# Will this change to a Trainium2 kernel pass its check?

The kernel runs 3 model parts in a row (gemma, jetmoe, whisper) on the 8 cores of one Trainium2 chip. It is written with Tile and Bass and kept as a source tree under src/, which a build step joins into one file. The check builds it, runs it in the instruction-level simulator with the race detector on, and compares the outputs with a reference. The source before the change passes.

## The change

~~~diff
--- a/src/common/plan.py
+++ b/src/common/plan.py
@@ -67,8 +67,8 @@
     "temp": _on("temp", 0, 3584),
     "w_mid": _on("slot5", 0, 18432),
     "w_up": _on("slot7", 0, 18432),
-    "w_down": _on("slot3", 0, 18432),
-    "memT": _on("slot9", 0, 16384),
+    "w_down": _on("slot9", 0, 16384),
+    "memT": _on("slot3", 0, 18432),
     "kv": _on("routed", 0, 16384),
     "land": _on("slot0", 0, 16384),
     "small": _on("slot2", 0, 8192),
@@ -132,6 +132,7 @@
         "self_pT": 6,
         "self_mix": 5,
         "memT": (0, 1),
+        "kv_beside_sums": (4, 1),
         "kv": (2, 3, 4),
         "kv_last": (6, 7),
         "columns": (5, 6),
--- a/src/jetmoe/config.py
+++ b/src/jetmoe/config.py
@@ -43,7 +43,9 @@
     + [(r, 4, 10, 6) for r in range(10, 22, 4)]
 )
 COMPLETE = (7, 9, 12, 12)
-SEND_BEHIND = 2 * N_PIECES + COMPLETE[1]
+FIRST = COMPLETE[1] + 1
+URGENT = 2 * N_PIECES + FIRST
+SEND_BEHIND = URGENT - 1
 def input_shard_spec():
     return {
         "w_gate": (EIGHT, None, None),
--- a/src/jetmoe/down.py
+++ b/src/jetmoe/down.py
@@ -3,7 +3,7 @@
 from src.common.steps import critical, step
 from src.common.types import ACT, BF16, DVE, N_CORES, P, ts
 from src.jetmoe.config import (
-    COMPLETE, CUT_BANKS, DOWN, DOWN_BANKS, GROUPS, LAST, NF, N_BANKS, N_GROUPS, N_PIECES, PER_BANK, SEND_BEHIND, SUMS, TB,
+    COMPLETE, CUT_BANKS, DOWN, DOWN_BANKS, FIRST, GROUPS, LAST, NF, N_BANKS, N_GROUPS, N_PIECES, PER_BANK, SEND_BEHIND, SUMS, TB,
     TURN_BANKS, WIN, in_batch,
 )
 from src.jetmoe.routed import slots_matmul
@@ -68,7 +68,6 @@
     i, at = in_batch(g)
     src, dst = k.bank[TURN_BANKS[g][u]][:].bitcast(BF16)[:, 0:width], k.y_send[i][:, u, at : at + width]
     step(getattr(k.nc, name), [(p.turned[g], u + 1)], lambda: copy(k.nc, (DVE, ACT)[u], dst, src), p.rows[g])
-FIRST = COMPLETE[1] + 1
 SHARED_BEHIND = {n: n - 1 for n in range(1, TB + 1)}
 TURN_BEHIND = COMPLETE[0] + 2
 def piece_slots(k, first, end):
@@ -76,10 +75,11 @@
 def down_section(k, p):
     b = k.bank
     done = {
+        (p.summed, 1): piece_slots(k, 0, 2),
         (p.sent, TB): [k.s_send, k.hs_all, k.wsd],
         (p.rows[0], 2): [k.y_send[0], b[0], b[1]],
         (p.rows[1], 2): [k.y_send[1], b[2], b[3], b[6], b[7], k.yw, k.const.ident],
-        (p.full[1], 1): [b[4], b[5], k.hid, *piece_slots(k, 0, FIRST)],
+        (p.full[1], 1): [b[4], b[5], k.hid, *piece_slots(k, 2, FIRST)],
     }
     with critical(k, "down", done):
         for n in range(FIRST):
--- a/src/jetmoe/order.py
+++ b/src/jetmoe/order.py
@@ -94,12 +94,12 @@
     place_send(k)
 def rows(k):
     down_section(k, k.p)
-    k.map.free("sg", "hs_all")
+    k.map.free("sg", "hs_all", "slot3", "slot4")
     shared_rows_exchange(k)
     k.arrivals = [send_rows(k, i) for i in range(LAST)]
 def last_rows(k):
     last_rows_section(k, k.p)
-    k.map.free(*(f"slot{i}" for i in range(RING)), "routed")
+    k.map.free(*(f"slot{i}" for i in range(RING) if i not in (3, 4)), "routed")
     k.arrivals.append(send_rows(k, LAST))
 def collect_first(k):
     for i in range(LAST):
--- a/src/schedule.py
+++ b/src/schedule.py
@@ -6,7 +6,7 @@
 from src.gemma.plan import place_output
 from src.gemma.order_mlp import down_tile, end as end_gemma, first_units, last_share, other_units
 from src.jetmoe.combine import store, sum_batch
-from src.jetmoe.config import D as D_JETMOE, EARLY, LAST, OWN, RING, TB, batch_columns
+from src.jetmoe.config import D as D_JETMOE, EARLY, LAST, OWN, RING, TB, URGENT, batch_columns
 from src.jetmoe.loads import load_gates, load_ring, weight_pieces
 from src.jetmoe.order import (
     begin_start, collect_first, end, fall_back, first_part, fourth_part, gate_projection, gather, last_rows, last_sums,
@@ -16,12 +16,12 @@
 from src.jetmoe.plan import add_slots, place_gates, place_last_bank, place_ring
 from src.jetmoe.route import load_slots_in_use
 from src.whisper.config import D as D_WHISPER
-from src.whisper.loads import load_first, load_second
+from src.whisper.loads import load_first, load_keys, load_second
 from src.whisper.order import (
-    background, before_x, first_norm, first_residual, mix, mlp_half as whisper_mlp, queries, scores, second_residual,
+    before_x, first_keys, first_norm, first_residual, mix, mlp_half as whisper_mlp, queries, scores, second_residual,
     self_attention, spread_vectors,
 )
-from src.whisper.plan import open_exchange, place_first, place_late, place_middle, place_small, place_x
+from src.whisper.plan import open_exchange, place_first, place_keys, place_late, place_middle, place_small, place_x
 def early_pieces(j, end, after=None):
     first = len(j.ring.slots)
     add_slots(j, end)
@@ -79,7 +79,7 @@
     j.map.free("keep", "temp")
     place_x(w)
     gate_projection(j, w.x_landing)
-    load_ring(j, RING, None)
+    load_ring(j, RING, URGENT)
     up_projection(j)
 def jetmoe_to_whisper(j, w):
     def hand_on(k, i):
@@ -89,9 +89,13 @@
             to_everyone(k.ex, w.x_landing, slice(cols.start, cols.start + n), k.near[i][0:OWN:TB, 0, 0:n])
     rows(j)
     place_first(w)
+    place_keys(w)
+    load_keys(w)
+    load_ring(j, URGENT, None)
     load_first(w)
     w.warm = Warm(w, j.warm.zeros)
     before_x(w)
+    first_keys(w, [j.bank[b] for b in j.map.banks("turned")[0]])
     for i in range(LAST):
         sum_batch(j, i)
         hand_on(j, i)
@@ -102,7 +106,6 @@
     load_second(w, handed_on)
     open_exchange(w)
     collect_first(j)
-    background(w)
 def whisper(j, w):
     place_small(w)
     first_norm(w, lambda: last_sums(j))
--- a/src/whisper/cross_kv.py
+++ b/src/whisper/cross_kv.py
@@ -1,11 +1,19 @@
 from itertools import count
 from src.common.matmul import accumulate, affine, copy, turn
-from src.common.types import ACT, ALU, BF16, DVE, P, ts
+from src.common.types import ACT, ALU, BF16, DVE, F32, P, ts
 from src.whisper.config import HF, NF, NK
 from src.whisper.prologue import vector_units
+def borrowed(tiles):
+    def place(what, shape, dtype, turn):
+        bank, (p, *dims) = tiles[turn % len(tiles)][:], shape
+        bank = bank if dtype == F32 else bank.bitcast(dtype)
+        if len(dims) == 1:
+            return bank[0:p, 0 : dims[0]]
+        return bank[0:p, 0 : dims[0] * dims[1]].rearrange("p (a c) -> p a c", a=dims[0])
+    return place
 def transpose(k, f, half):
     def unit():
-        pt = k.map.bank("memT", [P, 5, P], BF16, turn=half)
+        pt = k.psum("memT", [P, 5, P], BF16, half)
         k.last = turn(k.nc, k.const.ident, [(pt[:, a, :], k.mem[f][:, 5 * half + a :: NK]) for a in range(5)])
         dst = k.memT[:, 5 * half : 5 * half + 5, ts(f, P)]
         return lambda: copy(k.nc, (DVE, ACT)[half], dst, pt[:])
@@ -60,9 +68,9 @@
 def reads(name, pending):
     return pending[0] == "T" and name[0] != "T" and pending[1] == name[1]
 def kv_units(k):
-    k.kv_banks, turns = "kv", count()
+    turns = count()
     def bank(shape):
-        return k.map.bank(k.kv_banks, shape, turn=next(turns))
+        return k.psum(k.kv_banks, shape, F32, next(turns))
     units = vector_units(k, bank)
     for f in range(NF):
         v = v_frames(k, f, bank)
--- a/src/whisper/loads.py
+++ b/src/whisper/loads.py
@@ -2,16 +2,19 @@
 from src.whisper.config import NK, NM
 def vectors(k):
     first = [(k.rowsA[n : n + 1], s) for n, s in enumerate(("g_a", "b_a"))]
-    first += [(k.b_qkv[:, n], "b_" + s) for n, s in enumerate("qkv")] + [(k.b_ck[:], "b_ck")]
+    first += [(k.b_qkv[:, n], "b_" + s) for n, s in enumerate("qkv")]
     norms = [(k.rowsB[n : n + 1], s) for n, s in enumerate(("g_c", "b_c", "g_m", "b_m"))]
     rest = [(k.rowsO[n : n + 1], s) for n, s in enumerate(("b_o", "b_co", "b_down"))]
     rest += [(k.b_cv[:], "b_cv"), (k.b_cq[:], "b_cq")]
-    groups = (([k.rowsA, k.b_qkv, k.b_ck], first), ([k.rowsB], norms), ([k.rowsO, k.b_cv, k.b_cq], rest))
+    groups = (([k.rowsA, k.b_qkv], first), ([k.rowsB], norms), ([k.rowsO, k.b_cv, k.b_cq], rest))
     return [Load(tiles, [(dst, as_row(k.ins[s])) for dst, s in rows]) for tiles, rows in groups]
 def halves(tiles, src):
     return [whole(tile, src[:, 5 * n : 5 * n + 5]) for n, tile in enumerate(tiles)]
 def mem(k, f):
     return whole(k.mem[f], by_tile(k.ins["mem"])[:, f])
+def load_keys(k):
+    keys = [mem(k, 0), *halves(k.w_ck, by_partition(k.ins["w_ck"])), *(mem(k, f) for f in (1, 2, 3))]
+    k.stream.section("whisper_keys", [whole(k.b_ck, as_row(k.ins["b_ck"])), *keys])
 def load_first(k):
     w_qkv = [whole(w, by_partition(k.ins["w_" + s])) for w, s in zip(k.w_qkv, "qkv")]
     k.stream.section("whisper_first", [*vectors(k), *w_qkv])
@@ -21,12 +24,9 @@
     full = Load([k.w_oO], [(k.w_oO[:, 0::2], wo[0:128]), (k.w_oO[:, 1::2], wo[192:320])])
     middle = Load([k.w_oC], [(k.w_oC[:].rearrange("p q c -> p (q c)"), mid)])
     up_bias = Load([k.b_up], [(k.b_up[:], as_row(k.ins["b_up"]))])
-    keys = [mem(k, 0), *halves(k.w_ck, by_partition(k.ins["w_ck"])), mem(k, 1), mem(k, 2)]
-    k.stream.section("whisper_second", [*keys, full, middle, mem(k, 3), up_bias], after=after, window=[(3, 3)])
-def middle_loads(k):
-    w_cq = whole(k.w_cq, by_partition(k.ins["w_cq"]))
-    groups = [mem(k, 4), w_cq, mem(k, 5)], halves(k.w_cv, by_partition(k.ins["w_cv"]))
-    return [[piece for load in group for piece in load.pieces] for group in groups]
+    loads = [mem(k, 4), full, middle, mem(k, 5), whole(k.w_cq, by_partition(k.ins["w_cq"]))]
+    values = halves(k.w_cv, by_partition(k.ins["w_cv"]))
+    k.stream.section("whisper_second", [*loads, *values, up_bias], after=after, window=[(3, 3)])
 def late_loads(k):
     ins = k.ins
     wco = ins["w_co"][:, :].rearrange("(i r) c -> r i c", r=320)
--- a/src/whisper/order.py
+++ b/src/whisper/order.py
@@ -7,9 +7,9 @@
     cross_mix, cross_norm, cross_out, cross_q, cross_q_tiles, cross_qc_tile, cross_scores, cross_softmax,
     cross_spread, cross_transpose, fold_cq, spread_cq, swap_cq,
 )
-from src.whisper.cross_kv import kv_units, reads, swap_k, swap_v
+from src.whisper.cross_kv import borrowed, kv_units, reads, swap_k, swap_v
 from src.whisper.layer_norm import ln1_normalize, ln1_transpose
-from src.whisper.loads import late_loads, middle_loads
+from src.whisper.loads import late_loads
 from src.whisper.mlp import (
     down, exchange_partials, final_residual, fold_up, gather_output, mlp, reduce_columns, store,
 )
@@ -25,16 +25,19 @@
 def spread_vectors(k):
     feature_columns(k, k.rowsA, k.lnA, k.map.bank("ln_rows", [P, NK, 2]))()
     qkv_bias(k)
-def background(k):
+def first_keys(k, banks):
+    k.kv_banks, k.psum = "kv_beside_sums", borrowed(banks)
     k.bg = Background(k, kv_units(k), reads)
-    k.late = late_loads(k)
-    k.middle = middle_loads(k)
+    k.bg.run("T00 T01 k_bias K00 T10 T11 K01 K10 K11")
+    k.bg.settle()
+    k.psum = k.map.bank
 def first_norm(k, meanwhile):
     ln1_normalize(k)
-    k.bg.run("T00 T01")
-    k.warm(3, 4)
+    k.bg.run("T20 T21")
+    k.bg.settle()
+    k.warm(2, 4)
     ln1_transpose(k)
-    meanwhile()
+    k.bg.run("K20 K21")
     out = residual_columns(k)
     project_qkv(k, 0)
     project_qkv(k, 1)
@@ -42,58 +45,58 @@
     evacuate_qk(k)
     swap_c(k)
     project_qkv(k, 2)
+    meanwhile()
+    k.kv_banks = "kv"
 def self_attention(k):
-    run = k.bg.run
+    run, k.bg.loads = k.bg.run, late_loads(k)
     self_transposes(k)
     self_scores(k, 0)
     self_scores(k, 1)
     evacuate_v(k)
-    run("k_bias K00a K01a")
-    k.warm(2, 0)
+    run("T30 T31 M0")
+    k.warm(1, 0)
     self_softmax(k, 0)
     self_softmax(k, 1)
     self_mix_transpose(k, (0, 1))
     k.warm(1, 0)
     self_mix_o(k)
     gather_mix_o(k)
-    run("K00b")
+    run("K30")
     self_transposes_c(k)
-    run("T10")
+    run("T40")
     self_scores(k, 2)
-    run("T11")
+    run("T41")
     self_softmax(k, 2)
-    run("K01b T20")
+    run("K31 T50")
     self_mix_transpose(k, (2,))
     k.warm(1, 4)
     self_mix_c(k)
     gather_mix_c(k)
     row_tables(k)
     clear_middle_head(k)
-    run("K10 K11 T21")
-    k.stream.behind(k.middle[0], k.last)
+    run("T51 M2 K40")
+    k.bg.settle()
+    swap_k(k, 0, 4)
 def first_residual(k):
     run = k.bg.run
-    run("M0 own K20")
+    run("own K41")
     k.res1 = residual(k, "residual", k.xb, 4, 0, "res1")
-    o_projection(k, lambda: run("K21 T30"), lambda: run("T31"))
-    k.stream.behind(k.middle[1], k.sums_sent)
+    o_projection(k, lambda: run("K50"), lambda: run("K51"))
 def queries(k):
     bg = k.bg
-    bg.run("norms K30")
-    bg.run("T40 K31")
+    bg.run("norms M4 v_bias")
+    bg.settle()
+    swap_k(k, 4, 6)
     fold_cq(k)
-    bg.loads += k.late
-    bg.run("T41 M2")
+    bg.run("V00 V01")
     spread_cq(k)
-    bg.run("K40")
-    swap_k(k, 0, 4)
-    bg.run("T50 T51 K41")
+    bg.run("V10")
     cross_q(k)
-    bg.run("K50 K51 M4 v_bias", load=False)
+    bg.run("V11", load=False)
     swap_cq(k)
     cross_q_tiles(k)
     bg.settle()
-    swap_k(k, 4, 6)
+    swap_v(k, 0, 2)
     k.kv_banks = "kv_last"
     k.res2 = residual(k, "residual2", k.x1f, 5, 2, "res2", more=6)
 def value(k, f, load=True):
@@ -101,9 +104,6 @@
     k.bg.settle()
     swap_v(k, f, f + 1)
 def scores(k):
-    k.bg.run("V00 V01 V10 V11")
-    k.bg.settle()
-    swap_v(k, 0, 2)
     cross_scores(k, 0)
     cross_qc_tile(k)
     cross_softmax(k, 0)
--- a/src/whisper/plan.py
+++ b/src/whisper/plan.py
@@ -34,6 +34,9 @@
     k.xn = m.tile("temp", "xn", [T, D])
     k.qk = m.tile("temp", "qk", [T, 2, CW])
     k.v = m.tile("temp", "v", [T, CW])
+def place_keys(k):
+    k.memT = k.map.tile("memT", "memT", [P, NK, HF])
+    k.kn = k.map.tile("memT", "kn", [P, 2 * HF])
 def place_middle(k):
     m = k.map
     k.mem += [m.tile("w_mid", f"mem{f}", [P, D]) for f in (4, 5)]
@@ -45,8 +48,6 @@
     k.b_up = m.tile("w_up", "b_up", [1, UP])
     k.w_down = m.tile("w_down", "w_down", [P, NM, D])
     k.P = [m.tile(region, f"P{j}", [120, 2 * HF]) for j, region in enumerate(("w_up", "w_down"))]
-    k.memT = m.tile("memT", "memT", [P, NK, HF])
-    k.kn = m.tile("kv", "kn", [P, 2 * HF])
     k.vn = m.tile("kv", "vn", [P, NF, 320])
     k.kco = m.tile("kv", "kco", [P, HF])
 def place_small(k):
~~~

## Review

The change moves memT to slot3 and w_down to slot9 and starts whisper's key work earlier. What do the regions of src/common/plan.py place where?

~~~text
$ cat -n src/common/plan.py | sed -n '1,80p'
1	SBUF_BYTES = 212_832
2	BANK_BYTES = 2048
3	N_BANKS = 8
4	def _stack(base, sizes):
5	    spans = {}
6	    for name, size in sizes.items():
7	        spans[name] = (base, size)
8	        base += size
9	    return spans
10	def _end(spans, name):
11	    return sum(spans[name])
12	_GEMMA = _stack(
13	    0,
14	    {
15	        "hid0": 18432,
16	        "hid1": 18432,
17	        "hid2": 18432,
18	        "hid3": 18432,
19	        "wo": 9216,
20	        "h2": 18432,
21	        "wr": 9216,
22	        "w0": 24576,
23	        "w1": 24576,
24	        "w2": 24576,
25	        "work": 22400,
26	        "keep": 4288,
27	        "gates": 256,
28	    },
29	)
30	_ALL = {"const": (_end(_GEMMA, "gates"), 1568)}
31	_GEMMA["w1_down"] = (_GEMMA["w1"][0], 8064)
32	_GEMMA["rows"] = (_GEMMA["w2"][0], 18432)
33	_GEMMA["mine"] = (_end(_GEMMA, "rows"), 4736)
34	def _slots(*places):
35	    spans = [(_GEMMA[name][0] + offset + 8192 * i, 8192) for name, offset, count in places for i in range(count)]
36	    return {f"slot{i}": span for i, span in enumerate(spans)}
37	_JETMOE = {
38	    **_slots(("w1", 8064, 2), ("wr", 0, 1), ("hid0", 0, 2), ("hid1", 0, 2), ("hid2", 0, 2), ("hid3", 0, 2)),
39	    "shared": (_GEMMA["work"][0], 16896),
40	    "early": (_GEMMA["work"][0] + 16896, 5504),
41	    "gates": _GEMMA["gates"],
42	    "route": (_GEMMA["h2"][0], 4512),
43	    "hidden": (_GEMMA["h2"][0], 3200),
44	    "zeros": (_GEMMA["wr"][0] + 8192, 1024),
45	    "hs_all": (_GEMMA["hid3"][0] + 16384, 11264),
46	    "arrive": (_GEMMA["h2"][0], 8192),
47	    "near": (_GEMMA["h2"][0] + 8192, 10240),
48	    "xT": (_GEMMA["w0"][0], 16384),
49	    "routed": (_GEMMA["w0"][0], 16384),
50	    "rows": (_GEMMA["w0"][0] + 16384, 16256),
51	    "sg": (_GEMMA["rows"][0], 14784),
52	    "temp": (_GEMMA["mine"][0], 3584),
53	    "keep": _GEMMA["keep"],
54	    "send": (_GEMMA["work"][0], 8192),
55	    "dense_a": (_GEMMA["hid3"][0] + 16384, 11264),
56	    "dense_b": (_GEMMA["rows"][0], 11264),
57	    "dense_w": (_GEMMA["h2"][0], 18432),
58	}
59	def _on(name, offset, size):
60	    return (_JETMOE[name][0] + offset, size)
61	_WHISPER = {
62	    "x": (_end(_JETMOE, "temp"), 2560),
63	    "load1": _on("sg", 0, 18432),
64	    "load2": _on("hs_all", 0, 11264),
65	    "load3": _on("shared", 8192, 8704),
66	    "keep": _on("keep", 0, 4288),
67	    "temp": _on("temp", 0, 3584),
68	    "w_mid": _on("slot5", 0, 18432),
69	    "w_up": _on("slot7", 0, 18432),
70	    "w_down": _on("slot3", 0, 18432),
71	    "memT": _on("slot9", 0, 16384),
72	    "kv": _on("routed", 0, 16384),
73	    "land": _on("slot0", 0, 16384),
74	    "small": _on("slot2", 0, 8192),
75	    "residual": _on("early", 0, 5504),
76	    "late1": _on("rows", 0, 12288),
77	    "residual2": _on("rows", 12288, 3968),
78	    "late2": _on("arrive", 0, 8192),
79	}
80	PLAN = {"all": _ALL, "gemma": _GEMMA, "jetmoe": _JETMOE, "whisper": _WHISPER}
~~~

slot3 starts at byte 0 (hid0) and slot4 at 8192; slot9 starts at 55296 and slot10 ends at 71680, where hs_all starts. So memT now lies over slot3, slot4 and the gap to 18432, and w_down over slot9 and slot10. Hazards to check: region sizes, PSUM banks. What does the rest of the file say about banks?

~~~text
$ cat -n src/common/plan.py | sed -n '80,159p'
80	PLAN = {"all": _ALL, "gemma": _GEMMA, "jetmoe": _JETMOE, "whisper": _WHISPER}
81	BANKS = {
82	    "gemma": {
83	        "xT": (0, 1, 6),
84	        "k": 2,
85	        "v": 3,
86	        "q": (4, 5),
87	        "rot": 7,
88	        "scores": 6,
89	        "pT": 1,
90	        "mix": 7,
91	        "g_a2": 0,
92	        "g_m2": 2,
93	        "y": (2, 3),
94	        "row_y": 1,
95	        "row_x": 7,
96	        "row_z": 0,
97	        "sum_y": 0,
98	        "sum_x": 6,
99	        "sum_z": 0,
100	        "x1T": 0,
101	        "r2": 6,
102	        "w_gate": (4, 2),
103	        "w_up": (5, 3),
104	        "w_gate_section": (0, 2, 4),
105	        "w_up_section": (1, 3, 5),
106	        "y2": (6, 7),
107	    },
108	    "jetmoe": {
109	        "route": 5,
110	        "weigh": 4,
111	        "all": tuple(range(N_BANKS)),
112	        "x_turned": (6, 0),
113	        "shared": (0, 0, 6, 0),
114	        "shared_turned": (6, 7),
115	        "shared_rows": (6, 7),
116	        "gathered": (1, 2, 3, 4, 5, 7),
117	        "dense": (1, 2, 3, 6),
118	        "cut": ({"vector": 0, "scalar": 1}, {"vector": 2, "scalar": 3}, {"vector": 4}, {"scalar": 5}),
119	        "turned": ((6, 7), (6, 7), (6, 7), (6, 7)),
120	        "sums": ({"vector": 0, "scalar": 1}, {"vector": 2, "scalar": 3}, {"vector": 2}, {"scalar": 3}),
121	    },
122	    "whisper": {
123	        "ln_rows": 5,
124	        "b_qkv": 4,
125	        "hT": (7, 5),
126	        "x_own": 4,
127	        "qk": 6,
128	        "v": 7,
129	        "qkT": 5,
130	        "qkcT": 7,
131	        "self_scores": (6, 5, 7),
132	        "self_pT": 6,
133	        "self_mix": 5,
134	        "memT": (0, 1),
135	        "kv": (2, 3, 4),
136	        "kv_last": (6, 7),
137	        "columns": (5, 6),
138	        "gram": 7,
139	        "cq_rows": 0,
140	        "cq_gb": 5,
141	        "cq": 7,
142	        "cqT": 7,
143	        "cqcT": 5,
144	        "cross_scores": (0, 3),
145	        "cross_pT": (0, 1, 3, 4),
146	        "norm": 0,
147	        "cross_mix": (2, 5),
148	        "upgb": 4,
149	        "x2T": 7,
150	        "up": (0, 1, 2, 3, 4),
151	        "spread3": 6,
152	        "down": (7, 5, 0),
153	        "reduce": 4,
154	    },
155	}
~~~

What tiles does src/whisper/plan.py place in memT, w_down, kv and the other regions, and with which shapes?

~~~text
$ cat -n src/whisper/plan.py | sed -n '1,80p'
1	from src.common.arena import Space
2	from src.common.types import F32, N_CORES, P
3	from src.whisper.config import CW, D, HF, NF, NK, NM, T, TC, UP
4	def place_x(k):
5	    k.x_landing = k.map.tile("x", "x", [P, D])
6	    k.x = k.x_landing[0:T, :]
7	def place_first(k):
8	    m: Space = k.map
9	    k.w_qkv = [m.tile("load1", "w_" + n, [P, NK, CW]) for n in "qkv"]
10	    k.w_ck = [m.tile("load1", f"w_ck{n}", [P, 5, 320]) for n in range(2)]
11	    k.b_qkv = m.tile("load1", "b_qkv", [1, 3, CW])
12	    k.b_ck = m.tile("load1", "b_ck", [1, 320])
13	    k.rowsO = m.tile("load1", "rowsO", [3, CW])
14	    k.b_cq = m.tile("load1", "b_cq", [1, CW])
15	    k.mem = [m.tile("load2", f"mem{f}", [P, D]) for f in range(4)]
16	    k.b_cv = m.tile("load2", "b_cv", [1, 320])
17	    k.w_oO = m.tile("load3", "w_oO", [P, N_CORES, CW])
18	    k.w_oC = m.tile("load3", "w_oC", [P, 2, CW])
19	    k.rowsA = m.tile("load3", "rowsA", [2, D])
20	    k.rowsB = m.tile("load3", "rowsB", [4, D])
21	    k.b_qkvb = m.tile("keep", "b_qkvb", [T, 3, CW])
22	    k.lnA = m.tile("keep", "lnA", [P, NK, 2], F32)
23	    k.lnB = m.tile("keep", "lnB", [P, NK, 4])
24	    k.mask = m.tile("keep", "mask", [T, T])
25	    k.second = m.tile("keep", "second", [1, 2])
26	    k.eps = m.tile("keep", "eps", [P, 1], F32)
27	    k.QA, k.QB, k.QC = (m.tile("keep", n, [P, 120]) for n in ("QA", "QB", "QC"))
28	    k.every16 = m.tile("keep", "every16", [P, 16])
29	    k.b_ckf = m.tile("keep", "b_ckf", [P, 3], F32)
30	    k.b_cvb = m.tile("keep", "b_cvb", [P, 320])
31	    k.own = m.tile("keep", "own", [80, 2, 7], F32)
32	    k.xb = m.tile("keep", "xb", [80, 2, T], F32)
33	    k.upGB = m.tile("keep", "upGB", [P, NM, 2], F32)
34	    k.xn = m.tile("temp", "xn", [T, D])
35	    k.qk = m.tile("temp", "qk", [T, 2, CW])
36	    k.v = m.tile("temp", "v", [T, CW])
37	def place_middle(k):
38	    m = k.map
39	    k.mem += [m.tile("w_mid", f"mem{f}", [P, D]) for f in (4, 5)]
40	    k.w_cq = m.tile("w_mid", "w_cq", [P, NK, CW])
41	    k.w_cv = [m.tile("w_mid", f"w_cv{n}", [P, 5, 320]) for n in range(2)]
42	    k.w_coO = m.tile("w_mid", "w_coO", [P, N_CORES, CW])
43	    k.w_up = m.tile("w_up", "w_up", [P, NK, UP])
44	    k.w_coC = m.tile("w_up", "w_coC", [64, 4, CW])
45	    k.b_up = m.tile("w_up", "b_up", [1, UP])
46	    k.w_down = m.tile("w_down", "w_down", [P, NM, D])
47	    k.P = [m.tile(region, f"P{j}", [120, 2 * HF]) for j, region in enumerate(("w_up", "w_down"))]
48	    k.memT = m.tile("memT", "memT", [P, NK, HF])
49	    k.kn = m.tile("kv", "kn", [P, 2 * HF])
50	    k.vn = m.tile("kv", "vn", [P, NF, 320])
51	    k.kco = m.tile("kv", "kco", [P, HF])
52	def place_small(k):
53	    m = k.map
54	    k.hT = m.tile("small", "hT", [P, NK, T])
55	    k.sP = m.tile("small", "sP", [T, 3, T])
56	    k.qkT = m.tile("small", "qkT", [P, 2, T])
57	    k.qkcT = m.tile("small", "qkcT", [64, 2, T])
58	    k.sPT = [m.tile("small", f"sPT{n}", [T, 2 - n, T]) for n in range(2)]
59	    k.mixO = m.tile("small", "mixO", [P, T])
60	    k.mixC = m.tile("small", "mixC", [32, T])
61	    k.s_mx, k.s_nm, k.s_sum, k.s_rl = (m.tile("small", "s_" + n, [T, 3], F32) for n in ("mx", "nm", "sum", "rl"))
62	    k.sel = m.tile("small", "sel", [120, 2, P])
63	    k.tok = m.tile("small", "tok", [120, 2, T])
64	    k.tokC = m.tile("small", "tokC", [120, TC])
65	def place_late(k):
66	    m = k.map
67	    k.PT = m.tile("late1", "PT", [P, 12, 240])
68	    k.cq_rows = m.tile("late1", "cq_rows", [2, 2, CW])
69	    k.row_of = m.tile("late1", "row_of", [2, 2, T])
70	    k.cq_gb = m.tile("late1", "cq_gb", [T, 2, CW], F32)
71	    k.cq = m.tile("late1", "cq", [T, CW])
72	    k.c_mx, k.c_nm, k.c_rl = (m.tile("late1", n, [120, 2], F32) for n in ("c_mx", "c_nm", "c_rl"))
73	    k.c_sum = m.tile("late1", "c_sum", [120, 3], F32)
74	    k.c_R = m.tile("late1", "c_R", [120, 2, T])
75	    k.c_RC = m.tile("late1", "c_RC", [120, TC])
76	    k.norm = m.tile("late1", "norm", [P, T + TC], F32)
77	    k.cmixO = m.tile("late1", "cmixO", [P, T])
78	    k.cmixC = m.tile("late1", "cmixC", [64, TC])
79	    k.res3 = m.tile("late1", "res3", [T, CW], F32)
80	    k.spread3 = m.tile("late2", "spread3", [P, 2, T], F32)
~~~

The placement of regions is known from src/common/plan.py lines 12 to 79; memT and kn were placed in place_middle and move to place_keys. What values do RING, N_PIECES, COMPLETE and LAST have in src/jetmoe/config.py?

~~~text
$ cat -n src/jetmoe/config.py | sed -n '1,80p'
1	from src.common.matmul import Accumulators
2	from src.common.plan import BANKS
3	from src.common.types import EIGHT, N_CORES, P
4	T = 512
5	TB = T // P
6	D = 2048
7	ND = D // P
8	E = 8
9	F = 2816
10	NF = F // P
11	FS = 1408
12	FSL = FS // N_CORES
13	FSA, FSB = P, FSL - P
14	FSJ = FSL // 16
15	DSL = D // N_CORES
16	OWN = T // N_CORES
17	QOWN = OWN // TB
18	EPS = 1e-5
19	CAP = 168
20	WIN = 32
21	STRIDE = 170
22	PER_BANK = 3
23	SUMS = Accumulators(PER_BANK, CAP, STRIDE)
24	N_BANKS = 8
25	UNIT = 2048
26	PIECE = 2 * UNIT
27	N_PIECES = ND * F // PIECE
28	BLOCKS_PER_PIECE = PIECE // P
29	RING = 11
30	EARLY = 5
31	BLOCKS_BEFORE = 11
32	GROUPS = ((0, 6), (6, 4), (10, 3), (13, 3))
33	N_GROUPS = len(GROUPS)
34	DOWN_BANKS = ((0, 3), (3, 3), (6, 2), (8, 2), (10, 3), (13, 3))
35	CUT_BANKS, TURN_BANKS, SUM_BANKS = (BANKS["jetmoe"][name] for name in ("cut", "turned", "sums"))
36	BATCHES = ((0,), (1,), (2, 3))
37	LAST = 2
38	IN_SBUF = (2, 4, 8)
39	DOWN = (
40	    [(r, 2, 0, 16) for r in range(0, 10, 2)]
41	    + [(r, 4, 0, 6) for r in range(10, 22, 4)]
42	    + [(r, 6, 6, 4) for r in range(10, 22, 6)]
43	    + [(r, 4, 10, 6) for r in range(10, 22, 4)]
44	)
45	COMPLETE = (7, 9, 12, 12)
46	SEND_BEHIND = 2 * N_PIECES + COMPLETE[1]
47	def input_shard_spec():
48	    return {
49	        "w_gate": (EIGHT, None, None),
50	        "w_up": (EIGHT, None, None),
51	        "w_down": (EIGHT, None, None),
52	        "w_sg": (None, EIGHT),
53	        "w_su": (None, EIGHT),
54	        "w_sd": (None, EIGHT),
55	    }
56	def batch_columns(i):
57	    first, (last, n) = GROUPS[BATCHES[i][0]][0], GROUPS[BATCHES[i][-1]]
58	    return slice(first * P, (last + n) * P)
59	def batch_width(i):
60	    return batch_columns(i).stop - batch_columns(i).start
61	def in_batch(g):
62	    i = next(i for i, groups in enumerate(BATCHES) if g in groups)
63	    return i, GROUPS[g][0] * P - batch_columns(i).start
~~~

From src/jetmoe/config.py, N_PIECES is 16*2816/4096 = 11, RING is 11 and URGENT 22+10 = 32. Where are bank and settle defined?

~~~text
$ grep -rnE 'def (behind|section|bank|banks|free|settle|run|critical|tile|place_send|step|vector_units|turn|whole|borrow)\b|^class ' src
src/jetmoe/order.py:112:def settle(k):
src/jetmoe/plan.py:63:def place_send(k):
src/jetmoe/routed.py:9:class Pipeline:
src/jetmoe/routed.py:25:class Projection:
src/jetmoe/routed.py:29:    def run(self, order, before=()):
src/whisper/cross_kv.py:29:    def whole():
src/whisper/cross_kv.py:64:    def bank(shape):
src/whisper/prologue.py:52:def vector_units(k, bank):
src/common/registers.py:7:class CoreIndex:
src/common/arena.py:10:class Arena:
src/common/arena.py:25:    def tile(self, layer, region, name, shape, dtype):
src/common/arena.py:33:    def bank(self, layer, bank, shape, dtype, name):
src/common/arena.py:37:class Space:
src/common/arena.py:40:    def tile(self, region, name, shape, dtype=BF16):
src/common/arena.py:44:    def free(self, *regions):
src/common/arena.py:47:    def banks(self, what):
src/common/arena.py:49:    def bank(self, what, shape, dtype=F32, turn=0):
src/common/spread.py:20:class SplitSpread:
src/common/stream.py:7:class Load:
src/common/stream.py:20:def whole(tile, src):
src/common/stream.py:22:class Stream:
src/common/stream.py:35:    def section(self, name, loads, after=None, window=()):
src/common/stream.py:61:    def behind(self, pieces, earlier):
src/common/order.py:3:def run(steps, count=None):
src/common/order.py:24:class Warm:
src/common/order.py:32:class Background:
src/common/order.py:37:    def run(self, names, load=True):
src/common/order.py:45:    def settle(self):
src/common/constants.py:2:class Constants:
src/common/steps.py:2:def critical(k, name, done):
src/common/steps.py:4:def step(engine, waits, issue, raises=None):
src/common/steps.py:12:    def behind(*waits):
src/common/ring.py:3:class Feed:
src/common/ring.py:24:class Ring:
src/common/ring.py:36:class Signals:
src/common/ring.py:44:class Blocks:
src/common/matmul.py:25:def turn(nc, ident, moves):
src/common/matmul.py:42:class Accumulators:
src/common/exchange.py:15:class Arrival:
src/common/exchange.py:20:class Exchange:
(47 lines in all)
~~~

The earlier lines show that the turned banks are 6 and 7 for each group, and borrowed turns banks 6 and 7 between units. How many evacuations does Background in src/common/order.py hold back?

~~~text
$ cat -n src/common/order.py | sed -n '1,75p'
1	from concourse import mybir
2	from src.common.types import P
3	def run(steps, count=None):
4	    while count is None or count > 0:
5	        try:
6	            next(steps)
7	        except StopIteration:
8	            return
9	        if count is not None:
10	            count -= 1
11	def start_after(tc, what, earlier, reason="keep bulk loads out of the exchange's way"):
12	    data = mybir.DependencyInfo(mybir.DependencyClass.Sync, mybir.DependencyReason.DATA)
13	    tc.add_manual_dep(what, earlier.ins.name, data, reason=reason)
14	def ignore(tc, later, earlier, reason):
15	    for one in earlier:
16	        tc.declare_no_dep(later.ins, one.ins, reason=reason)
17	def look_back(nc, tiles):
18	    nc.sync.keepalive_nop([nc.sync.lower_ap(tile[:]) for tile in tiles])
19	WIDTH = 512
20	def make_zeros(k, region):
21	    zeros = k.map.tile(region, "zeros", [P, WIDTH])
22	    k.nc.vector.memset(zeros[:], 0.0)
23	    return zeros
24	class Warm:
25	    def __init__(self, k, zeros, place=None):
26	        self.k, self.zeros = k, zeros
27	        self.place = place or (lambda bank: k.map.bank(bank, [P, WIDTH]))
28	    def __call__(self, count, bank):
29	        out, zeros = self.place(bank), self.zeros
30	        for _ in range(count):
31	            self.k.nc.tensor.matmul(out[:], zeros[:, 0:P], zeros[:], start=True, stop=True)
32	class Background:
33	    def __init__(self, k, units, needs):
34	        self.k, self.units, self.needs = k, units, needs
35	        self.evacuate, self.pending = None, ""
36	        self.loads = []
37	    def run(self, names, load=True):
38	        for name in names.split():
39	            assert not self.pending or not self.needs(name, self.pending), (name, self.pending)
40	            after = self.units.pop(name)()
41	            self.settle()
42	            self.evacuate, self.pending = after, name
43	            if self.loads and load:
44	                self.k.stream.behind([self.loads.pop(0)], self.k.last)
45	    def settle(self):
46	        if self.evacuate:
47	            self.evacuate()
48	        self.evacuate, self.pending = None, ""
~~~

Background holds one evacuation back. Which banks, tiles and turn numbers does each T, K and V unit use in src/whisper/cross_kv.py?

~~~text
$ cat -n src/whisper/cross_kv.py | sed -n '1,80p'
1	from itertools import count
2	from src.common.matmul import accumulate, affine, copy, turn
3	from src.common.types import ACT, ALU, BF16, DVE, P, ts
4	from src.whisper.config import HF, NF, NK
5	from src.whisper.prologue import vector_units
6	def transpose(k, f, half):
7	    def unit():
8	        pt = k.map.bank("memT", [P, 5, P], BF16, turn=half)
9	        k.last = turn(k.nc, k.const.ident, [(pt[:, a, :], k.mem[f][:, 5 * half + a :: NK]) for a in range(5)])
10	        dst = k.memT[:, 5 * half : 5 * half + 5, ts(f, P)]
11	        return lambda: copy(k.nc, (DVE, ACT)[half], dst, pt[:])
12	    return unit
13	def k_heads(k, f, n, bank):
14	    cell = {}
15	    dst, bias = k.kn[:, HF * n + 128 * f : HF * n + 128 * f + 128], k.b_ckf[:, n : n + 1]
16	    cols = slice(192 * n, 192 * n + 128)
17	    def multiply(half):
18	        pairs = [(k.w_ck[half][:, a, cols], k.memT[:, 5 * half + a, ts(f, P)]) for a in range(5)]
19	        k.last = accumulate(k.nc, cell["ps"][:], pairs, first=half == 0, last=half == 1)
20	    def first():
21	        cell["ps"] = bank([P, P])
22	        multiply(0)
23	    def second():
24	        multiply(1)
25	        ps = cell["ps"]
26	        if n == 0:
27	            return lambda: k.nc.vector.tensor_scalar(out=dst, in0=ps[:], scalar1=bias, scalar2=None, op0=ALU.add)
28	        return lambda: affine(k.nc, ACT, dst, ps[:], 1.0, bias)
29	    def whole():
30	        first()
31	        return second()
32	    return first, second, whole
33	def k_middle(k, f, bank):
34	    def unit():
35	        ps = bank([P, P])
36	        for a in range(NK):
37	            for b in range(2):
38	                k.nc.tensor.matmul(
39	                    ps[64 * b : 64 * b + 64, :], lhsT=k.w_ck[a // 5][:, a % 5, 128:192],
40	                    rhs=k.memT[:, a, ts(f + b, P)], start=a == 0, stop=a == NK - 1,
41	                )
42	        def out():
43	            for b in range(2):
44	                half = slice(64 * b, 64 * b + 64)
45	                affine(k.nc, ACT, k.kco[0:64, ts(f + b, P)], ps[half, :], 1.0, k.b_ckf[half, 2:3])
46	        return out
47	    return unit
48	def v_frames(k, f, bank):
49	    cell = {}
50	    def pairs(half):
51	        return [(k.memT[:, 5 * half + a, ts(f, P)], k.w_cv[half][:, a, :]) for a in range(5)]
52	    def first():
53	        cell["ps"] = bank([P, 320])
54	        k.last = accumulate(k.nc, cell["ps"][:], pairs(0), last=False)
55	    def second():
56	        ps = cell["ps"]
57	        k.last = accumulate(k.nc, ps[:], pairs(1), first=False)
58	        return lambda: k.nc.vector.tensor_tensor(out=k.vn[:, f, :], in0=ps[:], in1=k.b_cvb[:], op=ALU.add)
59	    return first, second
60	def reads(name, pending):
61	    return pending[0] == "T" and name[0] != "T" and pending[1] == name[1]
62	def kv_units(k):
63	    k.kv_banks, turns = "kv", count()
64	    def bank(shape):
65	        return k.map.bank(k.kv_banks, shape, turn=next(turns))
66	    units = vector_units(k, bank)
67	    for f in range(NF):
68	        v = v_frames(k, f, bank)
69	        for n in range(2):
70	            units[f"T{f}{n}"] = transpose(k, f, n)
71	            for part, unit in zip(("a", "b", ""), k_heads(k, f, n, bank)):
72	                units[f"K{f}{n}{part}"] = unit
73	            units[f"V{f}{n}"] = v[n]
74	        if f % 2 == 0:
75	            units[f"M{f}"] = k_middle(k, f, bank)
76	    return units
77	def swap_k(k, lo, hi):
78	    at = slice(128 * lo, 128 * hi)
79	    def moves(par):
80	        other = (1 - par) * HF
~~~

The vector units share the turn counter with the K and V units. Which banks do the vector units in src/whisper/prologue.py take?

~~~text
$ cat -n src/whisper/prologue.py | sed -n '1,80p'
1	import concourse.bass as bass
2	from src.common.constants import select
3	from src.common.matmul import copy, product, turn
4	from src.common.registers import by_core
5	from src.common.spread import feature_columns, gather_columns, spread_row
6	from src.common.types import ACT, ALU, AX, BF16, DVE, P, PE
7	from src.whisper.config import CW, EPS, HF, MASKED, NA, NB, NK, T, TC
8	def core_registers(k):
9	    values = dict(
10	        o_at=lambda r: 32 * (r % 2), c_at=lambda r: 128 - 128 * (r % 2), col0=lambda r: CW * r,
11	        k_at=lambda r: HF * (r % 2), t_at=lambda r: TC * (r % 2),
12	    )
13	    for name, value in by_core(k, PE, k.nc.tensor, values).items():
14	        setattr(k, name, value)
15	def constants(k):
16	    nc = k.nc
17	    nc.gpsimd.memset(k.mask[:], 0.0)
18	    select(nc, k.mask[:], ALU.is_ge, MASKED, 0, 1, -1)
19	    nc.vector.memset(k.second[:, 0:1], 0.0)
20	    nc.vector.memset(k.second[:, 1:2], 1.0)
21	    nc.vector.memset(k.eps[:], EPS)
22	    for t in (k.QA, k.QB, k.QC):
23	        nc.vector.memset(t[:], 0.0)
24	    with nc.allow_low_precision("sums of one 1 and zeros"):
25	        by_row = k.const.ident[:].rearrange("p (r s) -> p s r", s=16)
26	        nc.vector.tensor_reduce(out=k.every16[:], in_=by_row, axis=AX, op=ALU.add)
27	def clear_middle_head(k):
28	    for t in (k.kco, k.kcr):
29	        k.nc.gpsimd.memset(t[64:128, :], 0.0)
30	def row_tables(k):
31	    nc = k.nc
32	    nc.gpsimd.memset(k.sel[:], 1.0)
33	    nc.gpsimd.memset(k.tok[:], 0.0)
34	    nc.gpsimd.memset(k.tokC[:], 0.0)
35	    for j, n in enumerate((NA, NB)):
36	        select(nc, k.sel[:, j, 0:64], ALU.is_ge, 0.0, n - 1, -1, 0)
37	        select(nc, k.sel[:, j, 64:128], ALU.is_ge, 0.0, -n, 1, 0)
38	        cols = k.tok[:, j, 0:NA] if j == 0 else k.tok[:, j, NA:T]
39	        select(nc, cols, ALU.not_equal, 1.0, 0, 1, -1)
40	        select(nc, cols, ALU.not_equal, 1.0, -n, 1, -1)
41	    select(nc, k.tokC[:], ALU.not_equal, 1.0, -2 * NB, 1, -1)
42	def qkv_bias(k):
43	    ps = k.map.bank("b_qkv", [T, 3, CW])
44	    spread_row(k, ps[:], k.b_qkv[:])
45	    copy(k.nc, ACT, k.b_qkvb[:], ps[:])
46	def own_columns(k, m):
47	    return bass.ds(k.col0 + m, CW // 2, 2)
48	def residual_columns(k):
49	    pt = k.map.bank("x_own", [80, 2, T], BF16)
50	    turn(k.nc, k.const.ident, [(pt[:, m, :], k.x[:, own_columns(k, m)]) for m in range(2)])
51	    return lambda: copy(k.nc, DVE, k.xb[:], pt[:])
52	def vector_units(k, bank):
53	    nc = k.nc
54	    def k_bias():
55	        ps = bank([P, 3])
56	        for n in range(2):
57	            gather_columns(k, ps[:, n : n + 1], k.b_ck[:, 192 * n : 192 * n + 128])
58	        for lo in (0, 64):
59	            gather_columns(k, ps[lo : lo + 64, 2:3], k.b_ck[:, 128:192])
60	        return lambda: copy(nc, DVE, k.b_ckf[:], ps[:])
61	    def norms():
62	        return feature_columns(k, k.rowsB, k.lnB, bank([P, NK, 4]))
63	    def own():
64	        ps = bank([80, 2, 7])
65	        for m in range(2):
66	            product(nc, ps[:, m, 0:4], k.rowsB[:, own_columns(k, m)], k.const.ident[:4, :4])
67	            gather_columns(k, ps[:, m, 4:7], k.rowsO[:, m::2])
68	        return lambda: copy(nc, DVE, k.own[:], ps[:])
69	    def v_bias():
70	        ps = bank([P, 320])
71	        spread_row(k, ps[:], k.b_cv[:])
72	        return lambda: copy(nc, ACT, k.b_cvb[:], ps[:])
73	    return dict(k_bias=k_bias, norms=norms, own=own, v_bias=v_bias)
~~~

first_norm would run K20 and K21 as turns 5 and 6 of kv_beside_sums, banks 1 and 4, leaving K21's evacuation pending when residual_columns claims x_own in bank 4. K21 would stay unevacuated past residual_columns, project_qkv, evacuate_qk, swap_c and meanwhile, up to the run in self_attention. Whether its later traced evacuation may be issued earlier is undecided. Does src use manual_schedule, or blocks that surround the whisper part?

~~~text
$ grep -rnE 'manual_schedule|tc\.block|tc\.If|issue_after|EngineType|x_own|sum_batch\(|first_norm\(|preserve' src
src/main.py:16:        with tc.manual_schedule():
src/jetmoe/order.py:81:    with k.tc.If(k.overflows > 0, label="dense"):
src/jetmoe/order.py:108:    sum_batch(k, LAST)
src/jetmoe/combine.py:51:def sum_batch(k, i):
src/whisper/prologue.py:49:    pt = k.map.bank("x_own", [80, 2, T], BF16)
src/whisper/order.py:32:def first_norm(k, meanwhile):
src/schedule.py:96:        sum_batch(j, i)
src/schedule.py:108:    first_norm(w, lambda: last_sums(j))
src/common/plan.py:126:        "x_own": 4,
src/common/types.py:8:    mybir.EngineType.PE,
src/common/types.py:9:    mybir.EngineType.DVE,
src/common/types.py:10:    mybir.EngineType.Activation,
src/common/types.py:11:    mybir.EngineType.Pool,
src/common/types.py:12:    mybir.EngineType.SP,
~~~

The grep showed line 16 of src/main.py to be the single manual_schedule line in src, without an engines argument; x_own is bank 4 at line 126 of plan.py. Which calls does that region enclose?

~~~text
$ cat -n src/main.py | sed -n '1,40p'
1	from src.common.context import Layer, Program
2	from src.gemma.config import input_shard_spec as spec_gemma
3	from src.jetmoe.config import input_shard_spec as spec_jetmoe
4	from src.schedule import run_program
5	from src.whisper.config import input_shard_spec as spec_whisper
6	LAYERS = {"gemma": spec_gemma, "jetmoe": spec_jetmoe, "whisper": spec_whisper}
7	def input_shard_spec():
8	    return {f"{layer}_{name}": cut for layer, spec in LAYERS.items() for name, cut in spec().items()}
9	def tile_stack_gemma_jetmoe_whisper_b_kernel(tc, ins, outs):
10	    with tc.sbuf_pool(name="sbuf", bufs=1) as sbuf, tc.psum_pool(name="psum", bufs=1) as psum:
11	        program = Program(tc, sbuf, psum)
12	        layers = []
13	        for layer, out in zip(LAYERS, outs):
14	            own = {name.removeprefix(layer + "_"): t for name, t in ins.items() if name.startswith(layer + "_")}
15	            layers.append(Layer(program, layer, own, out))
16	        with tc.manual_schedule():
17	            run_program(*layers)
~~~

run_program lies wholly inside manual_schedule(), so every engine keeps the traced order, and x_own in bank 4 waits for K21's evacuation. An ACT instruction between residual_columns and the next settle that needs later PE work would close the cycle. Which engines does sum_batch use in src/jetmoe/combine.py?

~~~text
$ cat -n src/jetmoe/combine.py | sed -n '1,80p'
1	from src.common.exchange import dealt
2	from src.common.handover import store_on_root
3	from src.common.matmul import copy, product, turn_out
4	from src.common.types import ACT, ALU, BF16, DVE, F32, P, SP, ts
5	from src.jetmoe.config import BATCHES, CAP, E, GROUPS, IN_SBUF, OWN, QOWN, SUM_BANKS, TB, WIN, batch_columns, in_batch
6	def owned_mask(k):
7	    k.mask_own = k.map.tile("route", "mask_own", [OWN, E], BF16)
8	    k.nc.vector.tensor_scalar(k.mask_own[:], k.gates_own[:], 0.0, None, ALU.not_equal)
9	def owned_products(k):
10	    for i, (lhsT, rhs) in enumerate(((k.own_before[:], k.total[:]), (k.lower[0:OWN, 0:OWN], k.mask_own[:]))):
11	        product(k.nc, k.route_ps[0:OWN, 32 + i * E : 32 + (i + 1) * E], lhsT, rhs)
12	def owned_positions(k):
13	    k.own_pos = k.map.tile("route", "own_pos", [OWN, 2, E], F32)
14	    copy(k.nc, DVE, k.own_pos[:].rearrange("m a e -> m (a e)"), k.route_ps[0:OWN, 32 : 32 + 2 * E])
15	def weigh_rows(k):
16	    nc, tile = k.nc, k.map.tile
17	    ext, loc, r1, weight = (tile("route", name, [OWN, E], F32) for name in ("ext", "loc", "r1", "weight"))
18	    nc.vector.tensor_scalar(ext[:], k.own_pos[:, 0, :], float(CAP - WIN), 0.0, ALU.subtract, ALU.max)
19	    nc.vector.tensor_tensor(loc[:], k.own_pos[:, 1, :], ext[:], ALU.add)
20	    nc.vector.scalar_tensor_tensor(r1[:], loc[:], 1.0, k.mask_own[:], ALU.add, ALU.mult)
21	    copy(nc, DVE, weight[:], k.gates_own[:])
22	    k.q = tile("route", "q", [OWN, 2, E, 16], BF16)
23	    index = k.iota1[0:OWN, 0:WIN].rearrange("p (u r) -> p u r", u=2)
24	    for e in range(E):
25	        nc.vector.tensor_scalar(
26	            k.q[:, :, e, :], index, r1[:, e : e + 1], weight[:, e : e + 1], ALU.is_equal, ALU.mult
27	        )
28	def weigh_turn(k):
29	    turn_out(k, "weigh", ACT, k.weigh[:], [k.q[:, u].rearrange("p e r -> p (e r)") for u in range(2)])
30	def send_rows(k, i):
31	    return k.ex.everyone(k.y_recv[i][:], k.y_send[i][:], tracked=i == 0, **dealt(2))
32	def sum_places(k, g):
33	    width, (_, at) = GROUPS[g][1] * P // len(SUM_BANKS[g]), in_batch(g)
34	    for n, (name, b) in enumerate(SUM_BANKS[g].items()):
35	        yield slice(at + n * width, at + (n + 1) * width), k.bank[b][0:OWN, 0:width], name
36	def start_sums(k, g):
37	    at = batch_columns(in_batch(g)[0]).start
38	    for cols, ob, _ in sum_places(k, g):
39	        sx = k.sx[:, at + cols.start : at + cols.stop]
40	        k.nc.tensor.matmul(ob, k.pair[:], sx, start=True, stop=False, skip_group_check=True)
41	def finish_sums(k, g):
42	    rows = k.y_recv[in_batch(g)[0]]
43	    for cols, ob, _ in sum_places(k, g):
44	        for u in range(2):
45	            k.nc.tensor.matmul(
46	                ob, k.weigh[:, u, :], rows[:, u, cols], start=False, stop=u == 1, skip_group_check=True
47	            )
48	def copy_sums(k, g):
49	    for cols, ob, name in sum_places(k, g):
50	        k.last_sum = copy(k.nc, DVE if name == "vector" else ACT, k.near[in_batch(g)[0]][0:OWN, 0, cols], ob)
51	def sum_batch(k, i):
52	    for g in BATCHES[i]:
53	        start_sums(k, g)
54	    k.arrivals[i].wait()
55	    for g in BATCHES[i]:
56	        finish_sums(k, g)
57	        copy_sums(k, g)
58	def collect(k, i):
59	    near, far = k.near[i], k.far[i]
60	    def place(rank):
61	        if rank < IN_SBUF[i]:
62	            return near[ts(rank % 2, OWN), rank // 2, :]
63	        return far[0][ts(rank - IN_SBUF[i], OWN), :]
64	    landing = [near[:], *(rows[:, :] for rows in far)]
65	    k.ex.root(place, near[0:OWN, 0, :], landing)
66	def store(k, i):
67	    cols, n = batch_columns(i), IN_SBUF[i] * QOWN
68	    out = k.out[:, cols].rearrange("(b q) f -> b q f", b=TB)
69	    near = [(out[b, 0:n, :].rearrange("(a q) f -> q a f", q=2 * QOWN), k.near[i][b:P:TB, :, :]) for b in range(TB)]
70	    far = [(out[:, n:P, :], rows[:, :].rearrange("(q b) f -> b q f", b=TB)) for rows in k.far[i]]
71	    store_on_root(k, {SP: near + far})
~~~

Line 50 of combine.py copies group 3 on ACT from bank 3 after PE matmuls of line 45, and meanwhile now stands behind x_own on PE, so the cycle closes. An out-of-room assert could come first. Which values do NK, NM, HF, NF and D have for the w_down and memT sums?

~~~text
$ grep -rnE '^(T|D|NK|NM|HF|NF|CW|UP|TC|NA|NB|P|N_CORES)\b.*=|^[A-Z, ]+ = ' src/whisper/config.py
2:T = 96
3:D = 1280
4:NK = 10
5:CW = 160
6:HF = 768
7:NF = 6
8:UP = 640
9:NM = 5
10:EPS = 1e-5
11:SCALE = 0.125
12:MASKED = -(2.0**100)
13:NA, NB, TC = 60, 36, 48
~~~

The grep showed NM 5, HF 768, NK 10. w_down needs 12800+3072 = 15872 of 16384 bytes, memT 15360+3072 = 18432 of 18432. One hazard fires on the lines read. Does the build refuse the cycle between PE and ACT around bank 4?

## Verdict

1. The change moves memT and w_down, splits the ring at 32, and starts the K units early.
2. Room: w_down 12800+3072 of 16384 bytes, memT and kn 15360+3072 of 18432; closed.
3. first_keys: Background holds back one evacuation and banks 6 and 7 alternate T00 to K11; closed.
4. Turns 0 to 4 are k_bias, K00, K01, K10, K11. In first_norm K20 takes turn 5 (bank 1) and K21 turn 6 (bank 4). K21's evacuation stays pending until the T30 run in self_attention.
5. residual_columns then makes x_own, also bank 4 (plan.py 126). Its PE transposes must wait for the last use of K21's tile, an ACT activation.
6. main.py 16 keeps all engines in traced order. On ACT, ahead of that activation, stands the group 3 copy of last_sums (combine.py 50), now after x_own; it needs PE matmuls (line 45) traced behind x_own. PE waits for ACT and ACT for PE. Before, pending T01 lay in bank 1, apart from x_own.
7. The cycle weighs most: the build likely refuses the kernel as a deadlock.

Forecast: deadlock.

## The check

~~~text
tile_stack_gemma_jetmoe_whisper_b.py: 50 modules, 3269 lines
E   concourse.bass_interp.DeadlockException: Deadlock detected!
E   Tile whisper_x_own_123_8059 (needed by I-8060, InstMatmult from src/common/matmul.py:28) is waiting for a slot of tag 'offset=8192 bytes=2048 bufs=1 align_bytes=32' of pool 'psum' (bufs=1); all of that tag's slots are held by whisper_kv_beside_sums_122_8047.
E   If the tiles on a line above must be live at the same time, raise bufs= for their tag or give some of them another tag.
E   If tiles on the same bytes must be live at the same time, give one of them other bytes, for example with offset= or a larger ring window.
Core 0 deadlocked waiting for tile slot whisper_x_own_123_8059 (space=PSUM, bytes=262144, tag=Some("offset=8192 bytes=2048 bufs=1 align_bytes=32_psum_98")) in I-8060
(cores stuck: [0]; every core's waits and its program are in check.log)
1 failed
~~~

## Finding the cause

The build stopped at whisper_x_own waiting for a slot held by whisper_kv_beside_sums_122, at bank 4 (offset 8192 = 4*2048), as traced. Swapping the pair to (1, 4) would put K20 in bank 4 and K21 in bank 1. Which other whisper lines claim banks, so that K21 pending in bank 1 meets no claim?

~~~text
$ grep -rnE '\.bank\(|turn_out\(|warm\(|kv_beside_sums' src/whisper
src/whisper/cross_attn.py:11:    rows = k.map.bank("cq_rows", [2, CW])
src/whisper/cross_attn.py:20:    ps = k.map.bank("cq_gb", [T, 2, CW])
src/whisper/cross_attn.py:26:    ps = k.map.bank("cq", [T, CW])
src/whisper/cross_attn.py:33:    pt = k.map.bank("cqT", [P, T], BF16)
src/whisper/cross_attn.py:40:    ptc = k.map.bank("cqcT", [64, TC])
src/whisper/cross_attn.py:44:    s = k.map.bank("cross_scores", [120, 3, 512], turn=j)
src/whisper/cross_attn.py:63:    pp = k.map.bank("cross_pT", [P, 6, 120], BF16, turn=2 * j + g)
src/whisper/cross_attn.py:82:    so = k.map.bank("norm", [P, T + TC])
src/whisper/cross_attn.py:89:        k.oT = k.map.bank("cross_mix", [P, T])
src/whisper/cross_attn.py:90:        k.oC = k.map.bank("cross_mix", [64, TC], turn=1)
src/whisper/prologue.py:43:    ps = k.map.bank("b_qkv", [T, 3, CW])
src/whisper/prologue.py:49:    pt = k.map.bank("x_own", [80, 2, T], BF16)
src/whisper/mlp.py:11:        k.upgb_ps = k.map.bank("upgb", [P, NM, 2])
src/whisper/mlp.py:19:    ups = [k.map.bank("up", [P, T], turn=m) for m in range(NM)]
src/whisper/mlp.py:57:    dn = [k.map.bank("down", [P, hi - lo, T], turn=b) for b, (lo, hi) in enumerate(PARTS)]
src/whisper/mlp.py:82:    pt = k.map.bank("x2T", [T, 2, 80])
src/whisper/mlp.py:89:    ps = k.map.bank("reduce", [T, CW])
src/whisper/order.py:26:    feature_columns(k, k.rowsA, k.lnA, k.map.bank("ln_rows", [P, NK, 2]))()
src/whisper/order.py:29:    k.kv_banks, k.psum = "kv_beside_sums", borrowed(banks)
src/whisper/order.py:38:    k.warm(2, 4)
src/whisper/order.py:57:    k.warm(1, 0)
src/whisper/order.py:61:    k.warm(1, 0)
src/whisper/order.py:72:    k.warm(1, 4)
src/whisper/order.py:121:    k.warm(1, 6)
src/whisper/order.py:125:    k.warm(1, 6)
src/whisper/order.py:129:    k.warm(6, 6)
src/whisper/order.py:131:    co_projection(k, lambda: k.warm(2, 3))
src/whisper/order.py:135:    k.warm(4, 6)
src/whisper/order.py:141:    k.warm(6, 5)
src/whisper/columns.py:24:    yps = [k.map.bank("columns", [80, T], turn=m) for m in range(2)]
src/whisper/self_attn.py:9:        k.qk_ps = k.map.bank("qk", [T, 2, CW])
src/whisper/self_attn.py:10:        k.v_ps = k.map.bank("v", [T, CW])
src/whisper/self_attn.py:18:    turn_out(k, "qkT", DVE, k.qkT[:], [k.qk[:, n, bass.ds(k.o_at, 128)] for n in range(2)])
src/whisper/self_attn.py:20:    ptc = k.map.bank("qkcT", [64, 2, T], BF16)
src/whisper/self_attn.py:28:    k.s_ps.append(k.map.bank("self_scores", [T, T], turn=h))
src/whisper/self_attn.py:42:    turn_out(k, "self_pT", DVE, k.sPT[len(heads) == 1][:], [k.sP[:, h, :] for h in heads])
src/whisper/self_attn.py:44:    mo = k.map.bank("self_mix", [P, 2, T])
src/whisper/self_attn.py:50:    mc = k.map.bank("self_mix", [32, T])
src/whisper/layer_norm.py:20:    pt = k.map.bank("hT", [P, 6, T], BF16)
src/whisper/layer_norm.py:21:    pt2 = k.map.bank("hT", [P, 4, T], BF16, turn=1)
~~~

The bank list shows no claim of bank 1 between first_norm and the T31 unit of self_attention, and x_own in bank 4. swap_k and the late loads now run earlier than before; are the tiles they write placed by then?

~~~text
$ cat -n src/schedule.py | sed -n '84,150p'
84	def jetmoe_to_whisper(j, w):
85	    def hand_on(k, i):
86	        cols = batch_columns(i)
87	        n = min(cols.stop, D_WHISPER) - cols.start
88	        if n > 0:
89	            to_everyone(k.ex, w.x_landing, slice(cols.start, cols.start + n), k.near[i][0:OWN:TB, 0, 0:n])
90	    rows(j)
91	    place_first(w)
92	    place_keys(w)
93	    load_keys(w)
94	    load_ring(j, URGENT, None)
95	    load_first(w)
96	    w.warm = Warm(w, j.warm.zeros)
97	    before_x(w)
98	    first_keys(w, [j.bank[b] for b in j.map.banks("turned")[0]])
99	    for i in range(LAST):
100	        sum_batch(j, i)
101	        hand_on(j, i)
102	    handed_on = j.last_sum
103	    last_rows(j)
104	    spread_vectors(w)
105	    place_middle(w)
106	    load_second(w, handed_on)
107	    open_exchange(w)
108	    collect_first(j)
109	def whisper(j, w):
110	    place_small(w)
111	    first_norm(w, lambda: last_sums(j))
112	    end(j)
113	    place_late(w)
114	    self_attention(w)
115	    first_residual(w)
116	    store(j, 0)
117	    queries(w)
118	    settle(j)
119	    scores(w)
120	    store(j, 1)
121	    store(j, 2)
122	    mix(w)
123	    second_residual(w)
124	    whisper_mlp(w)
125	def run_program(g, j, w):
126	    gemma(g, j)
127	    gemma_to_jetmoe(g, j)
128	    jetmoe(g, j, w)
129	    jetmoe_to_whisper(j, w)
130	    whisper(j, w)
~~~

In which order do the changed units, swaps and late loads stand in src/whisper/order.py after first_norm?

~~~text
$ cat -n src/whisper/order.py | sed -n '25,104p'
25	def spread_vectors(k):
26	    feature_columns(k, k.rowsA, k.lnA, k.map.bank("ln_rows", [P, NK, 2]))()
27	    qkv_bias(k)
28	def first_keys(k, banks):
29	    k.kv_banks, k.psum = "kv_beside_sums", borrowed(banks)
30	    k.bg = Background(k, kv_units(k), reads)
31	    k.bg.run("T00 T01 k_bias K00 T10 T11 K01 K10 K11")
32	    k.bg.settle()
33	    k.psum = k.map.bank
34	def first_norm(k, meanwhile):
35	    ln1_normalize(k)
36	    k.bg.run("T20 T21")
37	    k.bg.settle()
38	    k.warm(2, 4)
39	    ln1_transpose(k)
40	    k.bg.run("K20 K21")
41	    out = residual_columns(k)
42	    project_qkv(k, 0)
43	    project_qkv(k, 1)
44	    out()
45	    evacuate_qk(k)
46	    swap_c(k)
47	    project_qkv(k, 2)
48	    meanwhile()
49	    k.kv_banks = "kv"
50	def self_attention(k):
51	    run, k.bg.loads = k.bg.run, late_loads(k)
52	    self_transposes(k)
53	    self_scores(k, 0)
54	    self_scores(k, 1)
55	    evacuate_v(k)
56	    run("T30 T31 M0")
57	    k.warm(1, 0)
58	    self_softmax(k, 0)
59	    self_softmax(k, 1)
60	    self_mix_transpose(k, (0, 1))
61	    k.warm(1, 0)
62	    self_mix_o(k)
63	    gather_mix_o(k)
64	    run("K30")
65	    self_transposes_c(k)
66	    run("T40")
67	    self_scores(k, 2)
68	    run("T41")
69	    self_softmax(k, 2)
70	    run("K31 T50")
71	    self_mix_transpose(k, (2,))
72	    k.warm(1, 4)
73	    self_mix_c(k)
74	    gather_mix_c(k)
75	    row_tables(k)
76	    clear_middle_head(k)
77	    run("T51 M2 K40")
78	    k.bg.settle()
79	    swap_k(k, 0, 4)
80	def first_residual(k):
81	    run = k.bg.run
82	    run("own K41")
83	    k.res1 = residual(k, "residual", k.xb, 4, 0, "res1")
84	    o_projection(k, lambda: run("K50"), lambda: run("K51"))
85	def queries(k):
86	    bg = k.bg
87	    bg.run("norms M4 v_bias")
88	    bg.settle()
89	    swap_k(k, 4, 6)
90	    fold_cq(k)
91	    bg.run("V00 V01")
92	    spread_cq(k)
93	    bg.run("V10")
94	    cross_q(k)
95	    bg.run("V11", load=False)
96	    swap_cq(k)
97	    cross_q_tiles(k)
98	    bg.settle()
99	    swap_v(k, 0, 2)
100	    k.kv_banks = "kv_last"
101	    k.res2 = residual(k, "residual2", k.x1f, 5, 2, "res2", more=6)
102	def value(k, f, load=True):
103	    k.bg.run("V%d0 V%d1" % (f, f), load=load)
104	    k.bg.settle()
~~~

Where do the exchange landings and late tiles such as kcr and the swap destinations lie in src/whisper/plan.py?

~~~text
$ cat -n src/whisper/plan.py | sed -n '34,112p'
34	    k.xn = m.tile("temp", "xn", [T, D])
35	    k.qk = m.tile("temp", "qk", [T, 2, CW])
36	    k.v = m.tile("temp", "v", [T, CW])
37	def place_keys(k):
38	    k.memT = k.map.tile("memT", "memT", [P, NK, HF])
39	    k.kn = k.map.tile("memT", "kn", [P, 2 * HF])
40	def place_middle(k):
41	    m = k.map
42	    k.mem += [m.tile("w_mid", f"mem{f}", [P, D]) for f in (4, 5)]
43	    k.w_cq = m.tile("w_mid", "w_cq", [P, NK, CW])
44	    k.w_cv = [m.tile("w_mid", f"w_cv{n}", [P, 5, 320]) for n in range(2)]
45	    k.w_coO = m.tile("w_mid", "w_coO", [P, N_CORES, CW])
46	    k.w_up = m.tile("w_up", "w_up", [P, NK, UP])
47	    k.w_coC = m.tile("w_up", "w_coC", [64, 4, CW])
48	    k.b_up = m.tile("w_up", "b_up", [1, UP])
49	    k.w_down = m.tile("w_down", "w_down", [P, NM, D])
50	    k.P = [m.tile(region, f"P{j}", [120, 2 * HF]) for j, region in enumerate(("w_up", "w_down"))]
51	    k.vn = m.tile("kv", "vn", [P, NF, 320])
52	    k.kco = m.tile("kv", "kco", [P, HF])
53	def place_small(k):
54	    m = k.map
55	    k.hT = m.tile("small", "hT", [P, NK, T])
56	    k.sP = m.tile("small", "sP", [T, 3, T])
57	    k.qkT = m.tile("small", "qkT", [P, 2, T])
58	    k.qkcT = m.tile("small", "qkcT", [64, 2, T])
59	    k.sPT = [m.tile("small", f"sPT{n}", [T, 2 - n, T]) for n in range(2)]
60	    k.mixO = m.tile("small", "mixO", [P, T])
61	    k.mixC = m.tile("small", "mixC", [32, T])
62	    k.s_mx, k.s_nm, k.s_sum, k.s_rl = (m.tile("small", "s_" + n, [T, 3], F32) for n in ("mx", "nm", "sum", "rl"))
63	    k.sel = m.tile("small", "sel", [120, 2, P])
64	    k.tok = m.tile("small", "tok", [120, 2, T])
65	    k.tokC = m.tile("small", "tokC", [120, TC])
66	def place_late(k):
67	    m = k.map
68	    k.PT = m.tile("late1", "PT", [P, 12, 240])
69	    k.cq_rows = m.tile("late1", "cq_rows", [2, 2, CW])
70	    k.row_of = m.tile("late1", "row_of", [2, 2, T])
71	    k.cq_gb = m.tile("late1", "cq_gb", [T, 2, CW], F32)
72	    k.cq = m.tile("late1", "cq", [T, CW])
73	    k.c_mx, k.c_nm, k.c_rl = (m.tile("late1", n, [120, 2], F32) for n in ("c_mx", "c_nm", "c_rl"))
74	    k.c_sum = m.tile("late1", "c_sum", [120, 3], F32)
75	    k.c_R = m.tile("late1", "c_R", [120, 2, T])
76	    k.c_RC = m.tile("late1", "c_RC", [120, TC])
77	    k.norm = m.tile("late1", "norm", [P, T + TC], F32)
78	    k.cmixO = m.tile("late1", "cmixO", [P, T])
79	    k.cmixC = m.tile("late1", "cmixC", [64, TC])
80	    k.res3 = m.tile("late1", "res3", [T, CW], F32)
81	    k.spread3 = m.tile("late2", "spread3", [P, 2, T], F32)
82	    k.diag3 = m.tile("late2", "diag3", [T, 2, 2, T])
83	    k.hid = m.tile("late2", "hid", [P, NM, T])
84	    k.pre = m.tile("late2", "pre", [P, NM, T], F32)
85	    k.y3 = m.tile("late2", "y3", [P, NK, T])
86	    k.yc = m.tile("late2", "yc", [T, CW])
87	def open_exchange(k):
88	    m = k.map
89	    k.kx = m.tile("kv", "kx", [P, HF])
90	    k.kcr = m.tile("kv", "kcr", [P, HF])
91	    k.vr = m.tile("kv", "vr", [P, NF, 192])
92	    k.vo = m.tile("kv", "vo", [P, NF, P])
93	    k.qkc_in = m.tile("land", "qkc_in", [T, 2, 32])
94	    k.cqc = m.tile("land", "cqc", [T, 64])
95	    k.MO = m.tile("land", "MO", [P, N_CORES, T])
96	    k.MC = m.tile("land", "MC", [P, 2, T])
97	    k.X1, k.X2 = (m.tile("land", n, [P, NK, T]) for n in ("X1", "X2"))
98	    k.CO = m.tile("land", "CO", [P, N_CORES, T])
99	    k.CM = m.tile("land", "CM", [64, N_CORES, TC])
100	    k.ST1, k.ST2 = (m.tile("land", n, [T, N_CORES, 2], F32) for n in ("ST1", "ST2"))
101	    k.Y3 = m.tile("land", "Y3", [P, NK * T])
102	    k.OUT = m.tile("land", "OUT", [T, N_CORES, CW])
103	    k.landing = [k.qkc_in, k.cqc, k.MO, k.MC, k.X1, k.kx, k.kcr, k.vr, k.vo, k.CO, k.CM, k.X2, k.ST1, k.ST2, k.Y3]
104	    k.ex = k.net.open([*k.landing, k.OUT], sends=19, lanes=1, ledger=True)
~~~

The lines show place_late, place_middle and open_exchange ahead of the calls that use their tiles, and no bank 1 claim between first_norm and T31, which follows the settle of K21 in the T30 run. Does the check pass with kv_beside_sums in the order (1, 4)?

The message names whisper_x_own_123 at offset 8192 = 4*2048, bank 4, waiting for whisper_kv_beside_sums_122, K21's tile. first_keys uses turns 0 to 4, so K20 takes turn 5 and K21 turn 6 of (4, 1), banks 1 and 4. Background leaves K21's evacuation pending until the T30 run in self_attention, but residual_columns claims bank 4 directly after K21 (order.py 40 and 41). Under manual_schedule each engine keeps its traced order, and the ACT activation of K21 stands behind the ACT copy of last_sums, which needs PE matmuls traced behind x_own. The order (4, 1) of the new kv_beside_sums line set it off: the unit left pending got the bank of x_own.

~~~diff
--- a/src/common/plan.py
+++ b/src/common/plan.py
@@ -132,7 +132,7 @@
         "self_pT": 6,
         "self_mix": 5,
         "memT": (0, 1),
-        "kv_beside_sums": (4, 1),
+        "kv_beside_sums": (1, 4),
         "kv": (2, 3, 4),
         "kv_last": (6, 7),
         "columns": (5, 6),
~~~

K20 takes bank 4 and is evacuated on DVE when K21 runs, ahead of x_own; K21 takes bank 1 and is evacuated before T31 claims that bank. The build should then get past x_own, and the kernel likely passes, with all loads and swaps as the change meant them.

~~~text
tile_stack_gemma_jetmoe_whisper_b.py: 50 modules, 3269 lines
E   AssertionError: tile_critical(done=...) (traced at src/jetmoe/down.py:84): the body adds 4 to Sem189 (summed), but done= lists 1
1 failed
~~~

The bank cycle no longer stops the build; the new message says that the body of the section traced at down.py 84 adds 4 to summed while done lists 1. What exact rule for done counts do the library sources state?

~~~text
$ grep -rnE 'but done=|done= lists|the body adds|done=.*(count|value|final|total|several)' lib/concourse
(nothing)
~~~

~~~text
$ cat -n docs/trainium-docs/programming-models/02-tile.md | sed -n '114,172p'
(library or docs, not printed)
~~~

The grep in lib/concourse showed no line for the rule. Lines 161 and 168 of 02-tile.md did: a build is refused where Tile can count a total in the body other than the largest value listed for the semaphore, and the kernel has to reach exactly that total on every path. The example at line 140 lists a value with no tiles. Does the check pass with summed also listed at TB?

The message names the section traced at src/jetmoe/down.py:84 and summed: the body adds 4, but done lists 1. TB is 512/128 = 4 in src/jetmoe/config.py, and SHARED_BEHIND runs over each n from 1 to TB. The change added (p.summed, 1) for the slots of pieces 22 and 23 without an entry at the total, so the largest value listed for summed was 1, not the 4 that Tile counted. The value 1 itself is right for the two slots: their PE reads, n = 0 and 1, stand ahead of the first shared product.

~~~diff
--- a/src/jetmoe/down.py
+++ b/src/jetmoe/down.py
@@ -76,6 +76,7 @@
     b = k.bank
     done = {
         (p.summed, 1): piece_slots(k, 0, 2),
+        (p.summed, TB): [],
         (p.sent, TB): [k.s_send, k.hs_all, k.wsd],
         (p.rows[0], 2): [k.y_send[0], b[0], b[1]],
         (p.rows[1], 2): [k.y_send[1], b[2], b[3], b[6], b[7], k.yw, k.const.ident],
~~~

The largest listed value of summed is then 4, what the body adds, so the section should be accepted, and the last ring pieces still wait for the value 1. The kernel likely builds and passes; a fault further on that the earlier messages hid is still possible.

~~~text
tile_stack_gemma_jetmoe_whisper_b.py: 50 modules, 3270 lines
Relative error of output 0 in the simulator: 7.878e-03
Relative error of output 1 in the simulator: 8.921e-03
Relative error of output 2 in the simulator: 1.002e-02
1 passed
~~~

The fix was run again with one part left out at a time (lines of the changed kernel):
- src/common/plan.py:135: needed; without it: E   concourse.bass_interp.DeadlockException: Deadlock detected!
- src/jetmoe/down.py:79: needed; without it: E   AssertionError: tile_critical(done=...) (traced at src/jetmoe/down.py:84): the body adds 4 to Sem189 (summed), but done= lists 1

## Why

In the changed first_norm, K21 took turn 6 of kv_beside_sums (4, 1), bank 4, and its evacuation stayed pending while residual_columns claimed bank 4 for x_own. The build's deadlock message names x_own waiting for a slot held by a kv_beside_sums tile. With (1, 4) that message went, and leaving this part out of the passing fix brought a deadlock back. K21's ACT evacuation, traced behind the ACT copy of last_sums, whose PE matmuls are traced behind x_own, explains the cycle; the runs do not isolate that link.

The first try slipped in forecasting a likely pass: down_section listed summed only at 1, while its body adds 4.

At residual_columns, the deadlocking order had the pending unit in x_own's bank 4, whereas the source before (T01) and the passing version (K21) had it in bank 1.

Read before the verdict: src/common/plan.py:1-80, src/common/plan.py:80-159, src/whisper/plan.py:1-80, src/jetmoe/config.py:1-80, src/common/order.py:1-75, src/whisper/cross_kv.py:1-80, src/whisper/prologue.py:1-80, src/main.py:1-40, src/jetmoe/combine.py:1-80.
